# Will this change to a Trainium2 kernel pass its check?

The kernel runs 3 model parts in a row (pythia1b, helium, granmoe) on the 8 cores of one Trainium2 chip. It is written with Tile and Bass and kept as a source tree under src/, which a build step joins into one file. The check builds it, runs it in the instruction-level simulator with the race detector on, and compares the outputs with a reference. The source before the change passes.

## The change

~~~diff
--- a/src/schedule.py
+++ b/src/schedule.py
@@ -76,7 +76,6 @@
     rotation.emit(k)
     with Section(k) as s:
         down.grid(k, s, LATE, EVEN)
-    k.x.probe(p.probe[:], p.part[LATE][0][:, 0, 0:32], (1, 2, 3, 4, 5, 6, 7))
     k.x.scatter_parts(p.recv[LATE][0][:], p.part[LATE][0][:])
     with Section(k) as s:
         down.tiles(k, s, LATE, ODD)
@@ -120,6 +119,7 @@
         made = gate.products(k, s, gains, between)
         gate.finish(k, s, made, totals[2])
         nc.scalar.preload_act_table(ACT.Sqrt)
+    k.x.probe(p.probe[:], k.he.w_down[3][:, 0, 0:32], (1, 2, 3, 4, 5, 6, 7))
     rows.send(k, p.late_rows, p.rows[LATE])
     with Section(k) as s:
         down.early(k, s, 0, range(6, 8))
~~~

## Review

The diff moves k.x.probe in src/schedule.py from after down.grid(LATE, EVEN) to before rows.send, and changes its source from p.part[LATE][0] to k.he.w_down[3]. This read asks what stands around both hunks: which sends, waits and phases lie between the old and new places.

~~~text
$ cat -n src/schedule.py | sed -n '50,129p'
50	    p = k.py
51	    with Section(k) as s:
52	        k.stream.run(s, helium_load.gate_up(k, 0, range(4)))
53	        more = helium_load.gate_up(k, 0, range(4, 8), 1)
54	        k.stream.run(s, more[:4], 4)
55	        k.stream.run(s, more[4:], 2)
56	        rest = scores.emit(k, s)
57	        k.nc.scalar.preload_act_table(ACT.Gelu_apprx_tanh)
58	        late = up.Late(k, s)
59	        late.steps(2)
60	        project.turn_values(k, s)
61	        for one in rest:
62	            scores.divide(k, s, *one)
63	        late.steps(2)
64	        mix.turn(k, s, LATE)
65	        late.steps(2)
66	        mix.values(k, s, LATE)
67	        late.steps(1)
68	        mix.turn(k, s, EARLY)
69	        late.steps(1)
70	        mix.values(k, s, EARLY)
71	        late.finish()
72	        s.frees(k.mark["scores"], p.q, p.k)
73	    with Section(k) as s:
74	        tables.residual(k, s)
75	        rotation.spread(k, s)
76	    rotation.emit(k)
77	    with Section(k) as s:
78	        down.grid(k, s, LATE, EVEN)
79	    k.x.probe(p.probe[:], p.part[LATE][0][:, 0, 0:32], (1, 2, 3, 4, 5, 6, 7))
80	    k.x.scatter_parts(p.recv[LATE][0][:], p.part[LATE][0][:])
81	    with Section(k) as s:
82	        down.tiles(k, s, LATE, ODD)
83	    k.x.scatter_parts(p.recv[LATE][1][:], p.part[LATE][1][:])
84	def late_exchange(k):
85	    p = k.py
86	    with Section(k) as s:
87	        first = up.product(k, s, EARLY, 0)
88	        fold.late(k, s, 0)
89	        up.finish(k, s, EARLY, 0, *first)
90	        up.tiles(k, s, EARLY, (1, 2, 3))
91	        fold.late(k, s, 1)
92	    for j in range(2):
93	        k.x.gather_tiles(p.y[j][:], p.own[LATE][j][:])
94	def helium(k):
95	    nc, p = k.nc, k.py
96	    with Section(k) as s:
97	        more = [(k, s, EARLY, f, *up.product(k, s, EARLY, f)) for f in range(4, 8)]
98	        done, gains = more[-1][-1], []
99	        for which, rest in ((range(0, 2), more[:3]), (range(2, 4), more[3:]), (range(4, 8), [])):
100	            gains += helium_norm.gains(k, s, 0, which)
101	            for one in rest:
102	                up.finish(*one)
103	        odd_weights(k, s, gains[0], done)
104	        nc.scalar.preload_act_table(ACT.Sqrt)
105	        wait(nc.scalar, done)
106	        totals = [helium_norm.squares(k, s, 0)]
107	        keys.pad(k, s)
108	        k.stream.run(s, granmoe_load.cache(k, "k", 6) + granmoe_load.projections(k) + granmoe_load.cache(k, "v", 6))
109	        def odd_rows():
110	            gains.extend(helium_norm.gains(k, s, 1))
111	            totals.append(helium_norm.squares(k, s, 1, totals[0]))
112	        between = {4: lambda _: early_tile(k, s, 0),
113	                   5: lambda _: early_tile(k, s, 1),
114	                   6: lambda _: early_tile(k, s, 2),
115	                   7: lambda _: (odd_rows(), early_tile(k, s, 3)),
116	                   9: lambda _: totals.append(helium_norm.root(k, s, totals[1])),
117	                   10: lambda _: rows.turn(k, s, p.own[LATE], (0, 1), p.rows[LATE], p.rows[LATE][:, :, 0]),
118	                   11: lambda mark: (output.zeros(k, s, mark), early_tile(k, s, 4)),
119	                   12: lambda _: early_tile(k, s, 5)}
120	        made = gate.products(k, s, gains, between)
121	        gate.finish(k, s, made, totals[2])
122	        nc.scalar.preload_act_table(ACT.Sqrt)
123	    rows.send(k, p.late_rows, p.rows[LATE])
124	    with Section(k) as s:
125	        down.early(k, s, 0, range(6, 8))
126	    k.x.scatter_parts(p.recv[EARLY][0][:], p.part[EARLY][0][:])
127	    with Section(k) as s:
128	        down.early(k, s, 1, range(4))
129	        helium_down.grid(k, s)
~~~

The read showed the new probe sits after the helium Section closes at line 122 and before rows.send at 123. It did not show what probe does. This grep, from the names probe and w_down in the diff, asks where they are defined, placed and used.

~~~text
$ grep -rnE 'probe|w_down\b' src
src/main.py:9:        "pythia1b_w_up": cols, "pythia1b_b_up": (SPLIT,), "pythia1b_w_down": rows,
src/main.py:10:        "helium_w_gate": cols, "helium_w_up": cols, "helium_w_down": rows,
src/schedule.py:19:    targets = [*k.py.recv[LATE], *k.py.recv[EARLY], *k.py.y, k.gr.y1, *k.he.recv, k.he.recv24, k.gr.recv, k.py.rows[EARLY], k.py.probe]
src/schedule.py:79:    k.x.probe(p.probe[:], p.part[LATE][0][:, 0, 0:32], (1, 2, 3, 4, 5, 6, 7))
src/common/exchange.py:36:    def probe(self, dst, src, order):
src/pythia1b/down.py:10:    return pairs + [(p.w_down[f // 2][:, f % 2, cols], p.hid[half][f][:, rows]) for f in range(FF_TILES)]
src/pythia1b/down.py:13:    s.frees(done, p.w_o, *p.w_down, p.mix[half], *p.hid[half])
src/pythia1b/plan.py:15:        self.w_down = [a("mlp", 8192 * (5 + i), f"w_down{i}", [P, 2, 2048], BF, (0, 10)) for i in range(4)]
src/pythia1b/plan.py:51:        self.probe = a("small", 896, "probe", [P, 8, 32], BF, (0, 11))
src/pythia1b/load.py:31:    return loads + [(t, t[:], tiles(w("w_down")[256 * i:256 * i + 256, :])) for i, t in enumerate(p.w_down)]
src/helium/down.py:8:    return [(p.w_down[f // 2][0:n, f % 2, d * P:(d + 1) * P], p.hid[f][0:n]) for f, n in enumerate(FF)]
src/helium/down.py:24:    s.frees(done, *p.w_down, *p.hid)
src/helium/down.py:40:    s.frees(done, *p.w_down, *p.hid)
src/helium/plan.py:8:        self.w_down = [a("mlp", 8192 * (1 + i), f"h_w_down{i}", [P, 2, 2048], BF, (8, 9)) for i in range(3)]
src/helium/plan.py:9:        self.w_down.append(a("mlp", 32768, "h_w_down3", [P, 1, 2048], BF, (8, 9)))
src/helium/load.py:8:    p, w = k.he, k.ins["helium_w_down"]
src/helium/load.py:9:    loads = [(p.w_down[i], p.w_down[i][:], tiles(w[256 * i:256 * i + 256, :])) for i in range(3)]
src/helium/load.py:10:    return loads + [(p.w_down[3], p.w_down[3][0:112, 0, :], w[768:880, :])]
~~~

The grep placed h_w_down3 at mlp 32768 as [P, 1, 2048] in src/helium/plan.py:9, and src/helium/load.py:10 fills partitions 0:112, while the diff slices all partitions. This read, from the hit at src/common/exchange.py:36, asks what probe reads, waits on and increments.

~~~text
$ cat -n src/common/exchange.py | sed -n '1,75p'
1	from concourse import bass
2	from concourse.replica_groups import get_cc_xor_peer_info
3	from src.common.names import CORES, ENG
4	ALL = [list(range(CORES))]
5	ARMS = 128
6	class Exchange:
7	    def __init__(self, k, targets, slots):
8	        self.k = k
9	        self.guard = k.tc.collective(replica_groups=ALL, shared_outs=targets, sems=slots)
10	        self.cc = self.guard.__enter__()
11	        self.slot = 0
12	    def close(self):
13	        self.guard.__exit__(None, None, None)
14	    def send(self, dst, src, **pattern):
15	        sem = self.cc.sems[self.slot]
16	        self.slot += 1
17	        inc = self.cc.remote_dma_broadcast_einops(dst, src, remote_sem=sem, **pattern)
18	        self.cc.wait_inc(sem, inc, acquire=[dst])
19	    def scatter_parts(self, dst, src):
20	        self.send(dst, src, rearrange="R p S t -> S p R t")
21	    def gather_tiles(self, dst, src):
22	        self.send(dst, src, repeat="R p t -> S p R t")
23	    def send_home(self, whole, pairs):
24	        sem = self.cc.sems[self.slot]
25	        self.slot += 1
26	        for arm in self.k.tc.SwitchCoreId([ENG.Pool], n=ARMS):
27	            rank = arm.logical % CORES
28	            if rank:
29	                peer = get_cc_xor_peer_info(arm.logical, rank)
30	                to = dict(rid=peer.peer_routing_id, pnc=peer.peer_pid, write_sem=sem.sem)
31	                pieces = [([bass.Src(src)], [bass.Dst(dst, **to)]) for dst, src in pairs(rank)]
32	                self.cc.remote_dma_fused([bass.RemoteDMATransfer(dma_engine_mask=peer.peer_dma_mask, pieces=pieces)])
33	            else:
34	                masks = (get_cc_xor_peer_info(arm.logical + r, r).peer_dma_mask for r in range(1, CORES))
35	                self.cc.wait_inc(sem, sum(mask.bit_count() for mask in masks), acquire=whole)
36	    def probe(self, dst, src, order):
37	        sems = [None] + [self.cc.sems[self.slot + i] for i in range(7)]
38	        self.slot += 7
39	        for arm in self.k.tc.SwitchCoreId([ENG.Pool], n=ARMS):
40	            rank = arm.logical % CORES
41	            if rank:
42	                peer = get_cc_xor_peer_info(arm.logical, rank)
43	                to = dict(rid=peer.peer_routing_id, pnc=peer.peer_pid, write_sem=sems[rank].sem)
44	                self.cc.remote_dma_fused([bass.RemoteDMATransfer(dma_engine_mask=peer.peer_dma_mask, pieces=[([bass.Src(src)], [bass.Dst(dst[:, rank], **to)])])])
45	            else:
46	                masks = [get_cc_xor_peer_info(arm.logical + r, r).peer_dma_mask for r in range(1, CORES)]
47	                for r in order:
48	                    self.cc.wait_inc(sems[r], masks[r - 1].bit_count(), acquire=[dst], block_collective=True)
49	    def at_home(self, *engines):
50	        for arm in self.k.tc.SwitchCoreId(engines, n=ARMS):
51	            if arm.logical % CORES == 0:
52	                yield
~~~

src/common/exchange.py lines 36-48 showed that ranks 1-7 send src whole and rank 0 waits on seven separate slots taken at the current position. This read, from the hit at line 19 of src/schedule.py, asks how slots are made, in what order the phases run and where the helium weights are loaded.

~~~text
$ cat -n src/schedule.py | sed -n '1,49p'
1	from src.common import rows, setup, warm
2	from src.common.exchange import Exchange
3	from src.common.kernel import Kernel
4	from src.common.names import ACT, ENG
5	from src.common.order import Section, wait
6	from src.granmoe import keys, load as granmoe_load, mix as granmoe_mix, norm as granmoe_norm, output, project as granmoe_project
7	from src.granmoe import rotation, scores as granmoe_scores
8	from src.granmoe.plan import Plan as GranmoePlan
9	from src.helium import down as helium_down, fold as helium_fold, gate, load as helium_load, norm as helium_norm
10	from src.helium.plan import Plan as HeliumPlan
11	from src.pythia1b import down, fold, load, mix, norm, project, scores, tables, up
12	from src.pythia1b.config import EARLY, LATE
13	from src.pythia1b.plan import Plan as PythiaPlan
14	EVEN, ODD = range(0, 16, 2), range(1, 16, 2)
15	def run(tc, ins, outs):
16	    k = Kernel(tc, ins, outs)
17	    setup.place(k)
18	    k.py, k.he, k.gr = PythiaPlan(k), HeliumPlan(k), GranmoePlan(k)
19	    targets = [*k.py.recv[LATE], *k.py.recv[EARLY], *k.py.y, k.gr.y1, *k.he.recv, k.he.recv24, k.gr.recv, k.py.rows[EARLY], k.py.probe]
20	    with tc.manual_schedule():
21	        setup.early(k)
22	        first_loads(k)
23	        k.x = Exchange(k, [t[:] for t in targets] + [t[:, :, :, :] for t in (k.py.late_rows, k.he.all_rows)] + [k.py.all_first_rows[:, :, :]], 40)
24	        first_rows(k)
25	        attention_and_late_rows(k)
26	        late_exchange(k)
27	        granmoe(k, helium(k))
28	        ends(k)
29	        k.x.close()
30	    k.arena.close()
31	def first_loads(k):
32	    with Section(k) as s:
33	        load.rows(k, s)
34	        k.nc.scalar.preload_act_table(ACT.Sqrt)
35	        k.stream.batch(s, k.small[5], load.angles(k) + granmoe_load.angles(k), k.nc.scalar)
36	        k.stream.batch(s, k.small[0], k.vectors[0].loads(), k.nc.sync)
37	        k.stream.batch(s, k.small[1], k.vectors[1].loads(), k.nc.sync)
38	        wait(k.nc.gpsimd, k.mark["x", 2])
39	        s.frees(k.pool.up(k.nc.gpsimd.memset(k.py.seen[:], 0.0)), k.py.seen)
40	def first_rows(k):
41	    load.own_columns(k)
42	    with Section(k) as s:
43	        for name, marks in zip(("w_k", "w_q", "w_v"), (k.stream.run(s, w) for w in load.projections(k))):
44	            for i, mark in enumerate(marks):
45	                k.mark[name, i] = mark
46	        k.stream.run(s, load.weights(k))
47	        vectors, more = norm.emit(k, s)
48	        project.emit(k, s, vectors, more)
49	def attention_and_late_rows(k):
~~~

The earlier grep pointed to src/pythia1b/plan.py lines 15 and 51, where w_down and probe are placed. This read asks which Pythia tiles share the mlp bytes from 32768, and which phase pair the probe's bytes in small at 896 have.

~~~text
$ cat -n src/pythia1b/plan.py | sed -n '1,60p'
1	from src.common.names import BF, F32, P
2	from src.pythia1b.config import FF_TILES, HALF, K, Q, ROWS
3	class Plan:
4	    def __init__(self, k):
5	        a = k.arena.place
6	        self.w_k = a("early", 0, "w_k", [P, K, 256], BF, (0, 2))
7	        self.w_q = a("early", 8192, "w_q", [P, K, 256], BF, (0, 2))
8	        self.w_v = a("early", 16384, "w_v", [P, K, 256], BF, (0, 2))
9	        self.x = [a("early", 24576 + 4096 * i, f"x{i}", [P, 2048], BF, (0, 1)) for i in range(3)]
10	        self.xt = a("early", 36864, "xt", [P, K, ROWS], BF, (1, 2))
11	        self.ha = a("early", 49152, "ha", [P, K, ROWS + 2], BF, (1, 2))
12	        self.hm = a("hm", 0, "hm", [P, K, ROWS + 2], BF, (1, 6))
13	        self.w_o = a("mlp", 0, "w_o", [P, 2, 2048], BF, (0, 10))
14	        self.w_up = [a("mlp", 8192 * (1 + i), f"w_up{i}", [P, 4, 1024], BF, (0, 6)) for i in range(4)]
15	        self.w_down = [a("mlp", 8192 * (5 + i), f"w_down{i}", [P, 2, 2048], BF, (0, 10)) for i in range(4)]
16	        self.stats = a("att", 14208, "stats", [P, 2, 4, 6], F32, (1, 2))
17	        self.sums = a("att", 14400, "sums", [P, 2], F32, (1, 2))
18	        self.junk = a("att", 5376, "junk", [P, 2048], BF, (1, 1))
19	        self.mv = a("att", 14496, "mv", [P, 2, 3], F32, (1, 2))
20	        self.var = a("att", 14528, "var", [P, 2, 2], F32, (1, 2))
21	        self.split = a("att", 14560, "split", [P, 2, 2, 3], BF, (1, 2))
22	        self.mean = a("part", 6144, "mean_bc", [P, ROWS], F32, (2, 8))
23	        self.root = a("part", 7680, "root_bc", [P, ROWS], F32, (2, 8))
24	        self.tmp = [a("part", 9216 + 1536 * i, f"tmp{i}", [P, ROWS], F32, (2, 2)) for i in range(2)]
25	        self.pre = [a("part", 9216 + 768 * i, f"pre{i}", [P, HALF], F32, (3, 8)) for i in range(4)]
26	        self.folded = a("const", 1632, "folded", [P, 14, 2], F32, (2, 6))
27	        self.up_bias = a("const", 1760, "up_bias", [P, FF_TILES, 2], F32, (2, 6))
28	        self.soft = a("const", 1536, "soft", [Q, 4, 4], F32, (3, 4))
29	        self.bias = a("const", 1600, "bias_od", [P, 2], F32, (0, 11))
30	        self.xc = a("att", 2304, "xc", [P, 3, 256], BF, (1, 6))
31	        self.angle_rows = a("att", 1536, "angle_rows", [Q, 2, P], BF, (0, 1))
32	        self.angles = a("part", 2048, "angles", [Q, 4, 4, 32], BF, (0, 2))
33	        self.xct = a("att", 0, "xct", [P, 2, ROWS], BF, (0, 11))
34	        self.cos = a("att", 3840, "cos", [64, ROWS], BF, (0, 2))
35	        self.sin = a("att", 4608, "sin", [64, ROWS], BF, (0, 2))
36	        self.k = a("att", 5376, "k", [P, 2, ROWS], BF, (2, 4))
37	        self.q = a("att", 6912, "q", [P, 2, ROWS], BF, (2, 4))
38	        self.v = a("att", 8448, "v", [P, 3, 256], BF, (2, 4))
39	        self.vt = a("part", 0, "vt", [P, 2, ROWS], BF, (2, 4))
40	        self.turn = a("att", 9984, "turn", [64, 2, ROWS], F32, (2, 2))
41	        self.partner = a("att", 13056, "partner", [64, ROWS], BF, (2, 2))
42	        self.p = [a("att", 9984 + 768 * i, f"p{i}", [Q, ROWS], BF, (3, 4)) for i in range(4)]
43	        self.pt = [a("att", 3840, "pt_early", [P, 2, HALF], BF, (4, 4)), a("att", 13056, "pt_late", [P, 3, HALF], BF, (4, 4))]
44	        self.mix = [a("att", 1536, "mix_early", [P, 2, HALF], BF, (4, 10)), a("att", 4608, "mix_late", [P, 2, HALF], BF, (4, 5))]
45	        self.hid = [[a("hid", 3072 * (1 - h) + 384 * f, f"hid{h}{f}", [P, HALF], BF, (4, 5) if h else (6, 10)) for f in range(FF_TILES)] for h in range(2)]
46	        self.part = [[a("part", at + 3072 * j, f"part{h}{j}", [P, 8, HALF], BF, life) for j in range(2)] for h, (at, life) in enumerate(((6144, (8.5, 11)), (0, (5, 6))))]
47	        self.recv = [None, [a("late", 3072 * j, f"recv1{j}", [P, 8, HALF], BF, (0, 6)) for j in range(2)]]
48	        self.recv[0] = [a(*at, f"recv0{j}", [P, 8, HALF], BF, life) for j, (at, life) in enumerate(((("att", 2304), (7, 11)), (("late", 6144), (10, 11))))]
49	        self.y = [a("late", 6144 + 3072 * j, f"y{j}", [P, 8, HALF], BF, (0, 9)) for j in range(2)]
50	        self.own = [[a("small", 6144 + 768 * (1 - h) + 384 * j, f"own{h}{j}", shape, BF, (5, 11)) for j in range(2)] for h, shape in enumerate(([P, 2, Q], [P, HALF]))]
51	        self.probe = a("small", 896, "probe", [P, 8, 32], BF, (0, 11))
52	        self.seen = a("const", 1824, "seen", [1, 16], BF, (0, 1))
53	        self.acc = [a("early", 29824, "acc0", [P, 4, HALF], F32, (10, 10)), a("early", 56320, "acc1", [P, 4, HALF], F32, (6, 6))]
54	        self.first_rows = a("small", 384, "first_rows", [Q, 1, 256], BF, (10, 11))
55	        self.rows = [a("mlp", 20480, "rows01", [Q, 8, 256], BF, (10, 11)), a("small", 8448, "rows1", [Q, 2, 1, 256], BF, (6, 11))]
56	        self.all_first_rows = k.nc.dram_tensor("all_first_rows", [Q, 8, 256], BF)
57	        self.late_rows = k.nc.dram_tensor("late_rows", [Q, 2, 8, 256], BF)
~~~

The earlier grep pointed to src/helium/plan.py lines 8-9 for the placement of h_w_down3. This read asks what the phase pair (8, 9) attached to it belongs to and which Helium tiles lie near it in mlp.

~~~text
$ cat -n src/helium/plan.py | sed -n '1,50p'
1	from src.common.names import BF, F32, P
2	from src.helium.config import FF, LAST, ROWS, UNITS
3	class Plan:
4	    def __init__(self, k):
5	        a = k.arena.place
6	        self.w_gate = [a("early", 28160 * j, f"w_gate{j}", [P, 8, UNITS], BF, (3, 8)) for j in range(2)]
7	        self.w_up = [a("early", 28160 * j + 14080, f"h_w_up{j}", [P, 8, UNITS], BF, (3, 8)) for j in range(2)]
8	        self.w_down = [a("mlp", 8192 * (1 + i), f"h_w_down{i}", [P, 2, 2048], BF, (8, 9)) for i in range(3)]
9	        self.w_down.append(a("mlp", 32768, "h_w_down3", [P, 1, 2048], BF, (8, 9)))
10	        self.g = [a("early", 56320 + 768 * i, f"g{i}", [P, ROWS], F32, (8, 8)) for i in range(2)]
11	        self.u = [a("early", 57856 + 768 * i, f"u{i}", [P, ROWS], F32, (8, 8)) for i in range(2)]
12	        self.root = a("early", 59392, "root", [P, ROWS], F32, (8, 8))
13	        self.sq = [a("hm", 9216 + 1536 * i, f"sq{i}", [P, 4, ROWS], BF, (8, 8)) for i in range(2)]
14	        self.acc = [a("small", at, f"h_acc{i}", [P, 2, ROWS], F32, (8, 8)) for i, at in enumerate((9472, 1408))]
15	        self.sums = a("small", 11008, "h_sums", [P, ROWS], BF, (8, 8))
16	        self.h = [a("part", 3072 * j, f"h{j}", [P, 8, ROWS], BF, (8, 8)) for j in range(2)]
17	        self.hid = [a("hid", 384 * f, f"h_hid{f}", [P, ROWS], BF, (8, 9)) for f in range(len(FF))]
18	        self.part = [a("part", 3072 * j, f"h_part{j}", [P, 8, ROWS], BF, (9, 10)) for j in range(2)]
19	        self.recv = [a("late", 3072 * j, f"h_recv{j}", [P, 8, ROWS], BF, (9, 11)) for j in range(2)]
20	        n = LAST.stop - LAST.start
21	        self.part24 = a("hid", 2688, "h_part24", [P, 8, n], BF, (9, 10))
22	        self.recv24 = a("small", 11392, "h_recv24", [P, 8, n], BF, (0, 11))
23	        self.own24 = a("const", 1952, "h_own24", [P, n], BF, (0, 11))
24	        self.own = [a("small", 7680 + 384 * j, f"h_own{j}", [P, ROWS], BF, (10, 11)) for j in range(2)]
25	        self.rows = [a("mlp", 8192 + 512 * j, f"h_rows{j}", [96, 2, 1, P], BF, (10, 11)) for j in range(2)]
26	        self.all_rows = k.nc.dram_tensor("h_all_rows", [96, 2, 8, 2 * P], BF)
~~~

The plans showed that h_w_down3 at mlp 32768 takes the first 4096 bytes of Pythia w_up3 (8192 times 4, life (0, 6)), and that probe lives (0, 11). This grep, from arena.place, memset and the Helium load module, asks where placement is defined, what zeroes tiles, and which call loads Helium's down weights.

~~~text
$ grep -rnE 'memset|class Arena|def place|helium_load\.|load\.down|def (run|batch|frees|up)\b|h_w_down|memzero' src
src/schedule.py:15:def run(tc, ins, outs):
src/schedule.py:39:        s.frees(k.pool.up(k.nc.gpsimd.memset(k.py.seen[:], 0.0)), k.py.seen)
src/schedule.py:52:        k.stream.run(s, helium_load.gate_up(k, 0, range(4)))
src/schedule.py:53:        more = helium_load.gate_up(k, 0, range(4, 8), 1)
src/schedule.py:150:    marks = k.stream.run(s, helium_load.gate_up(k, 1))
src/schedule.py:154:    k.stream.run(s, helium_load.down(k) + granmoe_load.output(k))
src/common/arena.py:15:class Arena:
src/common/arena.py:28:    def place(self, region, at, name, shape, dtype, phases):
src/common/stream.py:15:    def batch(self, s, count, loads, queue):
src/common/stream.py:20:    def run(self, s, loads, depth=LANES):
src/common/order.py:7:    def up(self, inst, after=None, by=1):
src/common/order.py:37:    def frees(self, mark, *tensors):
src/common/constants.py:3:    nc.gpsimd.memset(t, 1.0)
src/common/constants.py:7:    nc.gpsimd.memset(t, 0.0)
src/common/setup.py:5:def place(k):
src/common/setup.py:15:    nc.vector.memset(k.gr.recv[:], 0.0)
src/common/setup.py:17:        nc.vector.memset(k.eps[:, i:i + 1], eps)
src/common/setup.py:18:    nc.vector.memset(k.ones[:], 1.0)
src/pythia1b/tables.py:17:    m = k.dve.up(k.nc.vector.memset(p.up_bias[:], 0.0))
src/granmoe/output.py:6:    p, memset = k.gr, k.nc.vector.memset
src/granmoe/output.py:8:    k.dve.up(memset(p.vn[:, 64:], 0.0))
src/granmoe/output.py:9:    k.dve.up(memset(p.pt[:], 0.0))
src/granmoe/output.py:10:    k.mark["qb0"] = k.dve.up(memset(p.qb[:], 0.0))
src/granmoe/rotation.py:13:    nc.gpsimd.memset(p.sel[:], 0.0)
src/granmoe/rotation.py:14:    nc.gpsimd.memset(p.swp[:], 0.0)
src/granmoe/keys.py:19:    there = k.dve.up(k.nc.vector.memset(k.gr.v[:, -64:], 0.0))
src/build.py:181:    def place(name):
src/helium/plan.py:8:        self.w_down = [a("mlp", 8192 * (1 + i), f"h_w_down{i}", [P, 2, 2048], BF, (8, 9)) for i in range(3)]
src/helium/plan.py:9:        self.w_down.append(a("mlp", 32768, "h_w_down3", [P, 1, 2048], BF, (8, 9)))
~~~

The grep above lists placement, memsets and the helium_load calls of src/. This grep in lib/concourse asks how the simulator treats a read of SBUF bytes that its current tensor has not written, and whether a DMA source is checked.

~~~text
$ grep -rnE '[Uu]ninit|unwritten|poison|never.written|stale (read|tensor)|not.initialized' lib/concourse
(library or docs, not printed)
~~~

The src grep showed no memset of Helium's w_down and one loader call, helium_load.down at src/schedule.py:154; the lib grep pointed to lib/concourse/timeline_sim.py:176, an option for uninitialised reads that is on by default. This read asks which function holds line 154 and from where it is called.

~~~text
$ cat -n src/schedule.py | sed -n '130,200p'
130	    k.x.scatter_parts(k.he.recv24[:], k.he.part24[:])
131	    with Section(k) as s:
132	        helium_down.tiles(k, s, (8, 10), (nc.scalar,))
133	        turned = keys.pairs(k, s, range(6))
134	        fold.early_on_dve(k, s, 0)
135	        helium_down.tiles(k, s, (12, 14), (nc.scalar,))
136	        turned += keys.pairs(k, s, range(6, 12))
137	        helium_down.tiles(k, s, (9,))
138	        helium_fold.last_rows(k, s)
139	    k.x.send(k.gr.y1[:], k.he.own24[:], repeat="R p t -> S p R t")
140	    k.x.scatter_parts(k.he.recv[0][:], k.he.part[0][:])
141	    with Section(k) as s:
142	        helium_down.tiles(k, s, range(11, 16, 2))
143	    k.x.scatter_parts(k.he.recv[1][:], k.he.part[1][:])
144	    return turned
145	def early_tile(k, s, j):
146	    wait(k.nc.tensor, k.mark["hid", EARLY, 7])
147	    down.early(k, s, 0, (j,))
148	def odd_weights(k, s, here, up_done):
149	    wait(k.nc.sync, here)
150	    marks = k.stream.run(s, helium_load.gate_up(k, 1))
151	    for half in range(2):
152	        k.mark["weights", 8 + 4 * half] = marks[2 * half:2 * half + 2]
153	    wait(k.nc.sync, up_done)
154	    k.stream.run(s, helium_load.down(k) + granmoe_load.output(k))
155	def granmoe(k, turned):
156	    p, he, out = k.py, k.he, k.outs
157	    scalar = k.nc.scalar
158	    granmoe_project.seen(k)
159	    with Section(k) as s:
160	        rows.turn_half(k, s, p.own[EARLY][0], p.first_rows, scalar)
161	        down.early(k, s, 1, (4,))
162	        h, squared = granmoe_norm.rows(k, s)
163	        wait(k.nc.sync, h)
164	        down.early(k, s, 1, (5,))
165	        root = granmoe_norm.root(k, s, squared)
166	        there = granmoe_project.emit(k, s, h, root)
167	        down.early(k, s, 1, (6,))
168	        new, marks = granmoe_project.turn(k, s, there)
169	        folded = helium_fold.tile_on_dve(k, s, 0)
170	        down.early(k, s, 1, (7,))
171	    rows.send_half(k, p.all_first_rows, p.first_rows)
172	    k.x.scatter_parts(p.recv[EARLY][1][:], p.part[EARLY][1][:])
173	    rows.store(k, [ENG.SP], rows.both(k.nc.sync, [p.rows[LATE]], p.late_rows, out[0][192:384, :]))
174	    with Section(k) as s:
175	        powers = granmoe_scores.emit(k, s, turned, *marks)
176	        rows.turn(k, s, he.own, (0,), he.rows[0], he.rows[0][:, :, 0], folded, engine=scalar)
177	    rows.send(k, he.all_rows[:, :, :, 0:128], he.rows[0])
178	    with Section(k) as s:
179	        product = helium_fold.product(k, s, 1)
180	        warm.fill(k, s, 8)
181	        there = granmoe_scores.divide(k, s, powers)
182	        folded = helium_fold.finish(k, s, 1, *product)
183	        there = granmoe_mix.turn(k, s, there)
184	        wait(k.nc.sync, there)
185	        rows.turn(k, s, he.own, (1,), he.rows[1], he.rows[1][:, :, 0], folded, engine=scalar)
186	        warm.fill(k, s, 3)
187	        there = granmoe_mix.values(k, s, [*there, new])
188	        warm.fill(k, s, 5)
189	        output.project(k, s, there)
190	    rows.send(k, he.all_rows[:, :, :, 128:256], he.rows[1])
191	    output.send(k)
192	    rows.store(k, [ENG.SP], [(k.nc.sync, p.first_rows[:, 0], out[0][0:96, 0:256]),
193	                            (k.nc.sync, p.all_first_rows[:, 1:8].rearrange("p r f -> p (r f)"), out[0][0:96, 256:])])
194	    with Section(k) as s:
195	        folded = fold.early(k, s, 1)
196	        warm.fill(k, s, 5)
197	        rows.turn_half(k, s, p.own[EARLY][1], p.rows[EARLY], k.nc.vector, folded)
198	    rows.send_half(k, p.rows[EARLY], p.rows[EARLY])
199	def ends(k):
200	    p, gr, he, outs = k.py, k.gr, k.he, k.outs
~~~

The src grep pointed to src/common/arena.py:28 as the place method. This read asks how a tile's phases claim and release bytes, and thus whether rows 112-127 of h_w_down3 can still count as written by the earlier tenant.

~~~text
$ cat -n src/common/arena.py | sed -n '1,60p'
1	from concourse import mybir
2	from src.common.names import BF, F32
3	REGIONS = {
4	    "const": 2752,
5	    "late": 12288,
6	    "small": 12064,
7	    "mlp": 73728,
8	    "early": 61504,
9	    "hm": 12352,
10	    "att": 14592,
11	    "hid": 6144,
12	    "part": 12288,
13	    "tail": 5120,
14	}
15	class Arena:
16	    def __init__(self, nc):
17	        self.nc = nc
18	        self.base, at = (nc.sbuf_base + 31) // 32 * 32, 0
19	        self.guard = nc.sbuf_tensor("arena", [128, sum(REGIONS.values())], mybir.dt.uint8)
20	        self.guard.__enter__()
21	        self.start = {}
22	        for name, size in REGIONS.items():
23	            self.start[name] = at
24	            at += size
25	        self.placed = []
26	    def close(self):
27	        self.guard.__exit__(None, None, None)
28	    def place(self, region, at, name, shape, dtype, phases):
29	        size = {BF: 2, F32: 4}[dtype]
30	        for n in shape[1:]:
31	            size *= n
32	        assert at % 32 == 0 and at + size <= REGIONS[region], (name, at, size, REGIONS[region])
33	        lo = self.start[region] + at
34	        for other, a, b, life in self.placed:
35	            if lo < b and a < lo + size:
36	                assert phases[0] > life[1] or life[0] > phases[1], f"{name} {phases} meets {other} {life}"
37	        self.placed.append((name, lo, lo + size, phases))
38	        return self.nc.alloc_sbuf_tensor_at(name, shape, dtype, offset=self.base + lo)
~~~

The load of h_w_down3 lies in odd_weights, called at src/schedule.py:103 in the Section that closes before the new probe. arena.py:34-38 checks phases and places raw tensors at fixed offsets, with no release. This read, from Section and frees, asks whether leaving a Section makes gpsimd wait for that load.

~~~text
$ cat -n src/common/order.py | sed -n '1,75p'
1	class Count:
2	    def __init__(self, tc, name):
3	        self.name, self.sem = name, tc.alloc_semaphore(name)
4	        self.n = 0
5	        self.entry = 0
6	        self.seen = {}
7	    def up(self, inst, after=None, by=1):
8	        if after is not None and after[1] > after[0].entry:
9	            inst.wait_op(after[0].sem, after[1] - after[0].entry, "sem-ge")
10	        inst.then_inc(self.sem, by)
11	        self.n += by
12	        return self, self.n
13	def flat(marks):
14	    for mark in marks:
15	        if isinstance(mark, list):
16	            yield from flat(mark)
17	        elif mark is not None:
18	            yield mark
19	def wait(engine, *marks):
20	    for mark in flat(marks):
21	        count, value = mark
22	        if value > count.entry and value > count.seen.get(engine, 0):
23	            engine.wait_ge(count.sem, value - count.entry)
24	            count.seen[engine] = value
25	class Section:
26	    def __init__(self, k):
27	        self.k, self.done, self.last, self.constants = k, {}, {}, {}
28	    def __enter__(self):
29	        for count in self.k.counts:
30	            count.entry = count.n
31	            count.seen = {}
32	        self.guard = self.k.tc.tile_critical(done=self.done)
33	        self.guard.__enter__()
34	        self.banks = {}
35	        self.k.section = self
36	        return self
37	    def frees(self, mark, *tensors):
38	        count, value = mark
39	        assert value > count.entry, "a mark from before this section"
40	        for t in tensors:
41	            before = self.last.get((t.name, count.name))
42	            self.last[t.name, count.name] = (count, max(value, before[1] if before else 0), t)
43	    def __exit__(self, *exc):
44	        if exc[0] is None:
45	            for bank in self.banks.values():
46	                for mark in flat([bank.free]):
47	                    if mark[1] > mark[0].entry:
48	                        self.frees(mark, bank.tensor)
49	            for count, value, t in self.last.values():
50	                self.done.setdefault((count.sem, value - count.entry), []).append(t[:])
51	            for count in self.k.counts:
52	                if count.n > count.entry:
53	                    self.done.setdefault((count.sem, count.n - count.entry), [])
54	            if self.done:
55	                self.done[next(iter(self.done))].extend(t[:] for t in self.constants.values())
56	            self.k.section = None
57	        return self.guard.__exit__(*exc)
~~~

The earlier lib grep pointed to lib/concourse/timeline_sim.py:176. This grep in lib/concourse asks what the check of uninitialised reads tracks: whether bytes count as written per address, or are forgotten when a second tensor is placed over them, and whether a DMA source is included.

~~~text
$ grep -rnE '[Uu]ninitiali[sz]ed.?(read|SBUF|byte|mem)|other tensor.s|different tensor|another tensor|last written by|alias(ed|ing) (tensor|read)' lib/concourse
(library or docs, not printed)
~~~

The lib grep pointed to lib/concourse/bass_interp_rust.pyi:462, where the default check raises on reads of unwritten bytes or another tensor's; whether a DMA source counts was not shown, though likely. The load writes h_w_down3 on partitions 0-111, the probe reads all, and Pythia's w_up3 shares the bytes. Does the run stop on partitions 112-127?

## Verdict

1. The change moves the probe after the helium Section and changes its source to columns 0:32 of h_w_down3, on all partitions.
2. Load order: odd_weights (schedule.py:103, 154) issues the load in the Section that closes at line 122. order.py:49-53 lists the final count of each semaphore advanced there in done. That gpsimd waits on it is likely; the library side was not read.
3. Slots: exchange.py:37-38 takes seven consecutive slots, in build order, the same on each core. The move adds no slot; other sends only shift. Rank 0 waits for each sender's slot separately. No deadlock was seen, but Pool order was not traced fully.
4. Later overwrite: phases (8, 9) let another tenant in after phase 9. Its writer was not read; this race stays open, weighed as small.
5. Contents: helium/load.py:10 writes partitions 0:112. helium/plan.py:9 places [P, 1, 2048] at mlp 32768, and exchange.py:44 sends src whole. The src grep shows no memset of h_w_down3. Partitions 112-127 therefore hold what came before: pythia1b/plan.py:14 puts w_up3 at 8192 * 4 = 32768.
6. bass_interp_rust.pyi:462 says that unwritten bytes or another tensor's raise by default. arena.py:38 makes a separate tensor for each placement, so partitions 112-127 belong to w_up3. The old source was p.part[LATE][0], the same one that scatter_parts sends. This risk weighs most: a bad read, with the DMA source likely checked.

Forecast: bad read.

## The check

~~~text
tile_stack_pythia1b_helium_granmoe.py: 49 modules, 1708 lines
E   concourse.bass_interp.WorkerFailure: Worker process crashed during simulation: 2 (exit code 1), 3 (exit code 1), 4 (exit code 1), 5 (exit code 1), 6 (exit code 1), 7 (exit code 1), 8 (exit code 1)
E   Worker 2 raised RuntimeError: Attempt to read data for sbuf tensor timed_kernel/h_w_down3_202 (id: 115) accessed memory that's potentially conflicting with
E     - timed_kernel/w_up3_115 (debug: Some(OpDebugInfo(OpDebugInfoData { op_name: None, tensorizer_id: None, filename: Some("tile_stack_pythia1b_helium_granmoe.py"), lineno: Some(104), bass_funcname: Some("common_arena__Arena.place"), kernel_name: Some("test_tile_stack_pythia1b_helium_granmoe:timed_kernel"), 
E    [len(self.mem_ids) = 172]
E   caused by RuntimeError: in instruction I-2210: OpDebugInfo(OpDebugInfoData { op_name: None, tensorizer_id: None, filename: Some("tile_stack_pythia1b_helium_granmoe.py"), lineno: Some(57), bass_funcname: Some("common_exchange__Exchange.probe"), kernel_name: Some("test_tile_stack_pythia1b_helium_granmoe:timed_kernel"), 
E   (The other workers' errors are in this exception's `raised`, and on stderr.)
1 failed
~~~

## Finding the cause

The run answered: workers 2-8, cores 1-7, raised in Exchange.probe, because h_w_down3 was read where w_up3 wrote last. A narrower source of 112 partitions follows from src/helium/load.py:10. This grep asks where remote_dma_fused is defined, to learn what it asks of the shape of source and destination.

~~~text
$ grep -rnE 'def remote_dma_fused|num_partitions|partition.*(divis|multiple|%)|def wait_inc' lib/concourse/tile.py
(library or docs, not printed)
~~~

The earlier read of src/common/exchange.py showed send_home using the same remote_dma_fused call with other pieces. This grep asks which sources in src/ of fewer than 128 partitions go through send_home, since those would show that such a transfer is accepted.

~~~text
$ grep -rnE 'send_home|def send|def both|def pairs|\.probe' src
src/schedule.py:19:    targets = [*k.py.recv[LATE], *k.py.recv[EARLY], *k.py.y, k.gr.y1, *k.he.recv, k.he.recv24, k.gr.recv, k.py.rows[EARLY], k.py.probe]
src/schedule.py:122:    k.x.probe(p.probe[:], k.he.w_down[3][:, 0, 0:32], (1, 2, 3, 4, 5, 6, 7))
src/common/rows.py:9:def send_half(k, dst, src):
src/common/rows.py:10:    k.x.send_home([dst[:, :, :]], lambda r: [(dst[:, r], src[:, 0])])
src/common/rows.py:20:def send(k, dst, src):
src/common/rows.py:21:    k.x.send_home([dst[:, :, :, :]], lambda r: [(dst[:, t, r, :], src[:, t, 0, :]) for t in range(2)])
src/common/rows.py:28:def both(queue, own, rows, out):
src/common/exchange.py:14:    def send(self, dst, src, **pattern):
src/common/exchange.py:23:    def send_home(self, whole, pairs):
src/pythia1b/plan.py:51:        self.probe = a("small", 896, "probe", [P, 8, 32], BF, (0, 11))
src/granmoe/output.py:21:def send(k):
src/granmoe/output.py:23:    k.x.send_home([recv[:]], lambda r: [(recv[:, r], recv[:, 0])])
src/granmoe/keys.py:21:def pairs(k, s, which):
~~~

src/common/rows.py:10 and 21 show other send_home calls, with first_rows of Q partitions among the tiles sent. The lib grep pointed to lib/concourse/tile.py:1141 for remote_dma_fused. This read asks what that call requires of partition counts and how its semaphore increments are counted.

~~~text
$ cat -n lib/concourse/tile.py | sed -n '1141,1220p'
(library or docs, not printed)
~~~

The verdict left open who writes the bytes of h_w_down3, mlp 32768 to 36864, after phase 9. This grep asks for each tile placed in mlp, since a later tenant there would need an order behind the probe's read.

~~~text
$ grep -rnE '"mlp"' src
src/common/arena.py:7:    "mlp": 73728,
src/pythia1b/plan.py:13:        self.w_o = a("mlp", 0, "w_o", [P, 2, 2048], BF, (0, 10))
src/pythia1b/plan.py:14:        self.w_up = [a("mlp", 8192 * (1 + i), f"w_up{i}", [P, 4, 1024], BF, (0, 6)) for i in range(4)]
src/pythia1b/plan.py:15:        self.w_down = [a("mlp", 8192 * (5 + i), f"w_down{i}", [P, 2, 2048], BF, (0, 10)) for i in range(4)]
src/pythia1b/plan.py:55:        self.rows = [a("mlp", 20480, "rows01", [Q, 8, 256], BF, (10, 11)), a("small", 8448, "rows1", [Q, 2, 1, 256], BF, (6, 11))]
src/granmoe/plan.py:13:        self.w_o = a("mlp", 36864, "g_w_o", [P, 1024], BF, (8, 10))
src/helium/plan.py:8:        self.w_down = [a("mlp", 8192 * (1 + i), f"h_w_down{i}", [P, 2, 2048], BF, (8, 9)) for i in range(3)]
src/helium/plan.py:9:        self.w_down.append(a("mlp", 32768, "h_w_down3", [P, 1, 2048], BF, (8, 9)))
src/helium/plan.py:25:        self.rows = [a("mlp", 8192 + 512 * j, f"h_rows{j}", [96, 2, 1, P], BF, (10, 11)) for j in range(2)]
~~~

The lines read, tile.py:1156, count one increment per engine in dma_engine_mask; they state no partition requirement. The placements in mlp show no later tenant at 32768-36864: h_w_down3 ends at 36864, where g_w_o starts, so the open overwrite is closed. Does the check pass once source and destination both stop at partition 112?

The message names a read of h_w_down3 that meets bytes of w_up3, in the remote_dma_fused of Exchange.probe, on workers 2-8, cores 1-7, which are the sending ranks. src/helium/load.py:10 fills only w_down[3][0:112, 0, :], the last rows w[768:880]. src/pythia1b/plan.py:14 and src/helium/plan.py:9 put both tiles at mlp 32768, so partitions 112-127 still hold what was written through w_up3. The changed probe at src/schedule.py:122 slices all 128 partitions of h_w_down3 and thus reads those 16. Its former source, p.part[LATE][0], was not short in this way. The patch sends partitions 0-111 and gives the destination the same range, so the probe still sits at its new place and still takes the Helium weights.

~~~diff
--- a/src/schedule.py
+++ b/src/schedule.py
@@ -119,7 +119,7 @@
         made = gate.products(k, s, gains, between)
         gate.finish(k, s, made, totals[2])
         nc.scalar.preload_act_table(ACT.Sqrt)
-    k.x.probe(p.probe[:], k.he.w_down[3][:, 0, 0:32], (1, 2, 3, 4, 5, 6, 7))
+    k.x.probe(p.probe[0:112], k.he.w_down[3][0:112, 0, 0:32], (1, 2, 3, 4, 5, 6, 7))
     rows.send(k, p.late_rows, p.rows[LATE])
     with Section(k) as s:
         down.early(k, s, 0, range(6, 8))
~~~

The check likely passes: the probe then reads only partitions that the Helium load writes, the increments still depend on the mask alone, and the placements show no later tile on those bytes. The remaining doubt is the order between the load and the send, which the Section's done list likely gives.

~~~text
tile_stack_pythia1b_helium_granmoe.py: 49 modules, 1708 lines
Relative error of output 0 in the simulator: 3.685e-03
Relative error of output 1 in the simulator: 4.500e-03
Relative error of output 2 in the simulator: 4.597e-03
1 passed
~~~

## Why

src/helium/load.py:10 fills h_w_down3 on partitions 0-111 only, while the changed probe at src/schedule.py:122 sliced all 128. src/helium/plan.py:9 and src/pythia1b/plan.py:14 place h_w_down3 and w_up3 both at mlp 32768, so partitions 112-127 still held bytes written through w_up3. Workers 2-8 raised in Exchange.probe, with a message naming both tensors. With source and destination cut to 0:112 and the probe left at its new place, the check passed. That patch narrowed both ends at once, so the runs do not separate them; the message names the read.

In these runs the probe failed when its source slice took in partitions that the tile's load had left to an earlier tile, and held with p.part[LATE][0] before the change and with h_w_down3 cut to its loaded partitions.

Read before the verdict: src/schedule.py:50-129, src/common/exchange.py:1-75, src/schedule.py:1-49, src/pythia1b/plan.py:1-60, src/helium/plan.py:1-50, src/schedule.py:130-200, src/common/arena.py:1-60, src/common/order.py:1-75.
